# Will this change to a Trainium2 kernel pass its check?

The kernel runs 3 model parts in a row (gptneo, yuan, nllbd) on the 8 cores of one Trainium2 chip. It is written with Tile and Bass and kept as a source tree under src/, which a build step joins into one file. The check builds it, runs it in the instruction-level simulator with the race detector on, and compares the outputs with a reference. The source before the change passes.

## The change

~~~diff
--- a/src/gptneo/norm.py
+++ b/src/gptneo/norm.py
@@ -1,4 +1,4 @@
-from src.common import flip
+from src.common import flip, vectors
 from src.common.norm import row_stats
 from src.common.types import ALU
 from src.common.vectors import ROWS, first
@@ -10,8 +10,9 @@
     row_stats(core, mem["g_x"], 2048, 1e-5, small[:, 0:24], small[:, 24:26], small[:, 26:28], "g_norm", 0)
     dve.wait_ge(sem["g_norm"], 4)
     dve.tensor_scalar(xn, mem["g_x"], small[:, 24:25], small[:, 27:28], ALU.subtract, ALU.mult).then_inc(sem["g_xn"], 1)
+    vectors.turn(core)
     pe.wait_ge(sem["g_xn"], 1)
-    for eng in (pe, act, dve):
+    for eng in (act, dve):
         eng.wait_ge(sem["vec"], 3)
     gain, bias = (mem["vec"][:, first(ROWS, n) :][:, 0:16] for n in ("gptneo_g_m", "gptneo_b_m"))
     flip.blocks(core, xn, mem["g_hT"], gain, bias, "g_tp", "g_hTa", "g_hTv")
--- a/src/main.py
+++ b/src/main.py
@@ -15,12 +15,10 @@
     nc = tc.nc
     core = Core(tc, ins, schedule.SEMS)
     mem = core.mem
-    with tc.tile_critical(name="front"):
-        schedule.front(core)
     with exchange.opened(core, schedule.SLOTS) as cc:
         core.open(cc, schedule.SLOTS)
-        with tc.tile_critical(name="rest"):
-            schedule.rest(core)
+        with tc.tile_critical(name="stack"):
+            schedule.run(core)
     nc.sync.dma_start(outs[0][:, :], mem["y0"].rearrange("p r f -> p (r f)"))
     for c in range(2):
         half = outs[1][:, 1024 * c : 1024 * c + 1024].rearrange("p (r f) -> p r f", r=8)
--- a/src/nllbd/plan.py
+++ b/src/nllbd/plan.py
@@ -1,19 +1,21 @@
+from src.common.exchange import ARRIVED
 SEMS = ["n_rows", "n_rowe", "n_mem", "n_meme", "n_pay", "n_payt", "n_paye", "n_payc", "n_stat", "n_u", "n_post"]
 SEMS += ["n_flip", "n_flipe", "n_sc", "n_max", "n_exp", "n_prob", "n_pt", "n_pte", "n_mix", "n_mixe", "n_x", "n_xc", "n_xs"]
 SEMS += ["n_ht", "n_hid", "n_dn", "n_dna", "n_dnv", "n_y2", "n_y2e"]
 SITES = ("a", "c", "m")
 SLOTS = [f"n_pay_{s}" for s in SITES] + ["n_mix_a", "n_mix_c", "n_parts", "n_y2_all"]
-W_QKV, W_O, W_CK, W_CV, MEM, W_CQ, W_CO, W_UP, W_DOWN = 29, 32, 33, 34, 35, 36, 37, 38, 39
+W_QKV, W_O, W_CQ, MEM, W_CK, W_CV, W_CO, W_UP, W_DOWN = 29, 32, 33, 34, 35, 36, 37, 38, 39
 WIDTH = {"a": 384, "c": 128, "m": 512}
 COL = {"a": 0, "c": 384, "m": 512}
 BIAS = {"a": "nllbd_b_q", "c": "nllbd_b_cq", "m": "nllbd_b_up"}
 def stream(core):
     mem, ins = core.mem, core.ins
     by_row = lambda n: ins["nllbd_" + n][:, :].rearrange("(r p) n -> p r n", p=128)
-    done = [("y_proj", 2)]
-    loads = [(mem["n_w_qkv"][:, :, 128 * i : 128 * i + 128], by_row("w_" + n), done) for i, n in enumerate("qkv")]
-    loads += [(mem["n_w_" + n], by_row("w_" + n), done) for n in ("o", "ck", "cv")]
-    loads += [(mem["n_mem"], ins["nllbd_mem"][:, :].rearrange("(c p) d -> p c d", p=128), [("y_sc", 32)])]
-    loads += [(mem["n_w_" + n], by_row("w_" + n), done) for n in ("cq", "co")]
-    return loads + [(mem["n_w_" + n], by_row("w_" + n), [("y_sc", 32)]) for n in ("up", "down")]
+    after = lambda slot: [(slot, ARRIVED)]
+    loads = [(mem["n_w_qkv"][:, :, 128 * i : 128 * i + 128], by_row("w_" + n), after("y_mix1")) for i, n in enumerate("qkv")]
+    loads += [(mem["n_w_" + n], by_row("w_" + n), after("n_pay_a")) for n in ("o", "cq")]
+    loads += [(mem["n_mem"], ins["nllbd_mem"][:, :].rearrange("(c p) d -> p c d", p=128), after("n_pay_a"))]
+    loads += [(mem["n_w_" + n], by_row("w_" + n), after("n_pay_a")) for n in ("ck", "cv")]
+    loads += [(mem["n_w_" + n], by_row("w_" + n), after("n_pay_c")) for n in ("co", "up")]
+    return loads + [(mem["n_w_down"], by_row("w_down"), after("n_pay_m"))]
 
--- a/src/schedule.py
+++ b/src/schedule.py
@@ -8,17 +8,15 @@
 from src.yuan import plan as yuan
 SEMS = consts.NAMES + stream.RING_NAMES + vectors.NAMES + gptneo.SEMS + yuan.SEMS + nllbd.SEMS
 SLOTS = exchange.SLOTS + gptneo.SLOTS + yuan.SLOTS + nllbd.SLOTS
-def front(core):
+def run(core):
     gptneo.load_input(core)
     vectors.load(core)
-    stream.issue(core, gptneo.stream(core)[: gptneo.DOWN], 0)
+    loads = gptneo.stream(core)
+    stream.issue(core, loads, 0)
+    stream.issue(core, loads + yuan.stream(core, core.nc.sync.partition_id()) + nllbd.stream(core), len(loads))
     consts.build(core)
-    vectors.turn(core)
+    pid = core.nc.gpsimd.partition_id()
     norm.run(core)
-def rest(core):
-    pid = core.nc.gpsimd.partition_id()
-    loads = gptneo.stream(core) + yuan.stream(core, core.nc.sync.partition_id()) + nllbd.stream(core)
-    stream.issue(core, loads, gptneo.DOWN)
     gptneo.own_input(core, pid)
     vectors.own_gains(core, pid)
     consts.build_late(core)
--- a/src/yuan/plan.py
+++ b/src/yuan/plan.py
@@ -1,4 +1,5 @@
 import concourse.bass as bass
+from src.common.exchange import ARRIVED
 SEMS = ["y_kt", "y_kta", "y_ktv", "y_norm", "y_tp", "y_hTa", "y_hTv", "y_proj", "y_rot", "y_qkv", "y_q", "y_qe", "y_sn", "y_sc"]
 SEMS += ["y_qx", "y_soft", "y_exp", "y_pn", "y_mx", "y_mix", "y_out", "y_y1", "y_res"]
 SLOTS = ["y_mix0", "y_mix1", "y_y1_all"]
@@ -19,5 +20,6 @@
     for c in range(2):
         cols = ins["yuan_w_o"][:, bass.ds(pid * 128 + 1024 * c, 128)].rearrange("(k p) n -> p k n", p=128)
         w_o.append((mem["y_w_o"][:, :, c, :], cols, [("y_proj", 2)]))
+    w[0][2].append(("g_y0_all", ARRIVED))
     return k[:2] + w + k[2:] + v[:4] + w_o + v[4:]
 
~~~

## Review

The change merges two critical sections, moves vectors.turn into norm.run, drops pe's wait on vec, and re-gates the weight stream on ARRIVED. What does src/schedule.py issue and in which order?

~~~text
$ cat -n src/schedule.py | sed -n '1,70p'
1	from src.common import consts, exchange, stream, vectors
2	from src.gptneo import down, norm, reduce, up
3	from src.gptneo import plan as gptneo
4	from src.nllbd import attend, ffn, prepare, residual, sources
5	from src.nllbd import norm as norms
6	from src.nllbd import plan as nllbd
7	from src.yuan import keys, output, project, rotary, scores, softmax, values
8	from src.yuan import plan as yuan
9	SEMS = consts.NAMES + stream.RING_NAMES + vectors.NAMES + gptneo.SEMS + yuan.SEMS + nllbd.SEMS
10	SLOTS = exchange.SLOTS + gptneo.SLOTS + yuan.SLOTS + nllbd.SLOTS
11	def front(core):
12	    gptneo.load_input(core)
13	    vectors.load(core)
14	    stream.issue(core, gptneo.stream(core)[: gptneo.DOWN], 0)
15	    consts.build(core)
16	    vectors.turn(core)
17	    norm.run(core)
18	def rest(core):
19	    pid = core.nc.gpsimd.partition_id()
20	    loads = gptneo.stream(core) + yuan.stream(core, core.nc.sync.partition_id()) + nllbd.stream(core)
21	    stream.issue(core, loads, gptneo.DOWN)
22	    gptneo.own_input(core, pid)
23	    vectors.own_gains(core, pid)
24	    consts.build_late(core)
25	    up.run(core)
26	    vectors.spread_turns(core)
27	    down.run(core)
28	    reduce.send_parts(core)
29	    keys.transpose(core, range(0, 8))
30	    reduce.run(core)
31	    output.residual(core, pid)
32	    keys.transpose(core, range(8, 12))
33	    project.run(core)
34	    rotary.turn(core)
35	    keys.transpose(core, range(12, 16))
36	    rotary.flip(core)
37	    rotary.expand(core, 0)
38	    scores.new(core)
39	    for n in range(16, 32):
40	        scores.cached(core, 0, [2 * n - 32, 2 * n - 31])
41	        keys.transpose(core, [n])
42	    rotary.expand(core, 1)
43	    softmax.run(core, 0)
44	    scores.cached(core, 1, range(32))
45	    values.run(core, 0, range(4))
46	    values.send(core, 0)
47	    softmax.run(core, 1)
48	    values.run(core, 1, range(3))
49	    output.part(core, 0)
50	    values.run(core, 1, [3])
51	    values.send(core, 1)
52	    prepare.row(core, 0, 0)
53	    output.part(core, 1)
54	    output.finish(core)
55	    decode(core)
56	def decode(core):
57	    mem = core.mem
58	    norms.send(core, 0, mem["y1_own"][:, 0:128], mem["y1_own"][:, 0:128])
59	    prepare.row(core, 0, 1)
60	    norms.project(core, 0)
61	    output.spread(core)
62	    attend.queries(core, 0)
63	    attend.run(core, 0)
64	    for c in range(3):
65	        sources.flip(core, c)
66	    residual.add(core, 0)
67	    norms.send(core, 1, mem["n_x"], mem["n_x_bf"])
68	    residual.keep(core, 0)
69	    prepare.row(core, 1, 0)
70	    prepare.row(core, 1, 1)
~~~

The change adds waits on slot semaphores and ARRIVED. Which files of src/ exist, so that the stream and vectors code can be opened?

~~~text
$ wc -l src/*
    1 src/NAME
  206 src/build.py
  122 src/common/arena.py
   17 src/common/consts.py
    9 src/common/core.py
    9 src/common/exchange.py
   25 src/common/flip.py
   25 src/common/memory.py
   13 src/common/norm.py
   10 src/common/stream.py
    5 src/common/types.py
   39 src/common/vectors.py
   24 src/gptneo/down.py
   17 src/gptneo/norm.py
   16 src/gptneo/plan.py
   23 src/gptneo/reduce.py
   24 src/gptneo/up.py
   28 src/main.py
   60 src/nllbd/attend.py
   48 src/nllbd/ffn.py
   43 src/nllbd/norm.py
   18 src/nllbd/plan.py
   25 src/nllbd/prepare.py
   30 src/nllbd/residual.py
   37 src/nllbd/sources.py
   83 src/schedule.py
   33 src/yuan/keys.py
   30 src/yuan/output.py
   22 src/yuan/plan.py
   30 src/yuan/project.py
   47 src/yuan/rotary.py
   20 src/yuan/scores.py
   42 src/yuan/softmax.py
   27 src/yuan/values.py
 1208 total
~~~

The schedule shows front and rest around line 11 to 55, with stream.issue at lines 14 and 21. How does stream.py order its loads and ring slots, and with which semaphores?

~~~text
$ cat -n src/common/stream.py | sed -n '1,10p'
1	RING = 8
2	RING_NAMES = [f"ring{i}" for i in range(RING)]
3	def issue(core, loads, start):
4	    sync = core.nc.sync
5	    for i, (dst, src, credits) in enumerate(loads[start:], start):
6	        if i >= RING:
7	            sync.wait_ge(core.sem[RING_NAMES[i % RING]], 16 * (i // RING))
8	        for name, value in credits:
9	            sync.wait_ge(core.sem[name], value)
10	        sync.dma_start(dst, src).then_inc(core.sem[RING_NAMES[i % RING]], 16)
~~~

The schedule calls vectors.load, turn, own_gains and spread_turns. Which engines run them and which counts of vec do they raise and wait for?

~~~text
$ cat -n src/common/vectors.py | sed -n '1,39p'
1	import concourse.bass as bass
2	NAMES = ["vrow", "brow", "vec", "gown"]
3	ROWS = {"gptneo_g_m": 16, "gptneo_b_m": 16, "yuan_g_a": 16}
4	ROWS |= {f"nllbd_{v}_{s}": 8 for s in "acm" for v in "gb"}
5	WIDTHS = {"gptneo_b_up": 1024, "gptneo_b_down": 256, "yuan_cos": 64, "yuan_sin": 64}
6	WIDTHS |= {f"nllbd_b_{n}": 512 if n == "up" else 128 for n in ("q", "k", "v", "cq", "up", "o", "co", "down", "ck", "cv")}
7	def first(table, name):
8	    names = list(table)
9	    return sum(table[n] for n in names[: names.index(name)])
10	def load(core):
11	    act, mem, ins, sem = core.nc.scalar, core.mem, core.ins, core.sem
12	    for n, rows in ROWS.items():
13	        at = first(ROWS, n)
14	        act.dma_start(mem["vrow"][at : at + rows, :], ins[n][:].rearrange("(r p) -> r p", p=128)).then_inc(sem["vrow"], 16)
15	    for n, width in WIDTHS.items():
16	        at = first(WIDTHS, n)
17	        src = ins[n][:, :] if n.startswith("yuan") else ins[n][:].unsqueeze(0)
18	        act.dma_start(mem["brow"][0:1, at : at + width], src).then_inc(sem["brow"], 16)
19	def turn(core):
20	    pe, dve, mem, sem = core.nc.tensor, core.nc.vector, core.mem, core.sem
21	    pe.wait_ge(sem["const"], 3)
22	    pe.wait_ge(sem["vrow"], 16 * len(ROWS))
23	    pe.transpose(mem["vec_p"], mem["vrow"][0:96, :], mem["ident"][0:96, 0:96]).then_inc(sem["vec"], 1)
24	    dve.wait_ge(sem["vec"], 1)
25	    dve.tensor_copy(mem["vec"], mem["vec_p"]).then_inc(sem["vec"], 1)
26	    dve.tensor_copy(mem["vec_bf"], mem["vec_p"]).then_inc(sem["vec"], 1)
27	def spread_turns(core):
28	    pe, dve, mem, sem = core.nc.tensor, core.nc.vector, core.mem, core.sem
29	    at = first(WIDTHS, "yuan_cos")
30	    pe.wait_ge(sem["brow"], 16 * len(WIDTHS))
31	    pe.matmul(mem["cs_p"], mem["ones"][0:1, :], mem["brow"][0:1, at : at + 128], start=True, stop=True).then_inc(sem["vec"], 1)
32	    dve.wait_ge(sem["vec"], 4)
33	    dve.tensor_copy(mem["cs"].rearrange("p a b -> p (a b)"), mem["cs_p"]).then_inc(sem["vec"], 1)
34	def own_gains(core, pid):
35	    pool, mem, sem = core.nc.gpsimd, core.mem, core.sem
36	    pool.wait_ge(sem["vec"], 3)
37	    for i, s in enumerate("acm"):
38	        x = pool.tensor_copy(mem["gown"][:, i : i + 1], mem["vec"][:, bass.ds(pid + first(ROWS, f"nllbd_g_{s}"), 1)])
39	    x.then_inc(sem["gown"], 1)
~~~

The schedule showed yuan.stream joined after gptneo.stream. What are its loads, their order and waits before the change?

~~~text
$ cat -n src/yuan/plan.py | sed -n '1,22p'
1	import concourse.bass as bass
2	SEMS = ["y_kt", "y_kta", "y_ktv", "y_norm", "y_tp", "y_hTa", "y_hTv", "y_proj", "y_rot", "y_qkv", "y_q", "y_qe", "y_sn", "y_sc"]
3	SEMS += ["y_qx", "y_soft", "y_exp", "y_pn", "y_mx", "y_mix", "y_out", "y_y1", "y_res"]
4	SLOTS = ["y_mix0", "y_mix1", "y_y1_all"]
5	K0, W_QKV, K0B, K1, V0, W_O, V1 = 8, 10, 13, 15, 19, 23, 25
6	BANKS = 32
7	def cache(core, which, chunk):
8	    src = core.ins[f"yuan_{which}_past"][:, :, :, :].rearrange("(n l) h (s j) e -> (l h s) n (j e)", l=2, j=4)
9	    dst = core.mem[f"y_{which}{chunk // 4}"]
10	    return dst[:, 8 * (chunk % 4) : 8 * (chunk % 4) + 8, :], src[:, 8 * chunk : 8 * chunk + 8, :]
11	def stream(core, pid):
12	    mem, ins = core.mem, core.ins
13	    w = [(mem["y_w_qkv"][:, :, i, :], ins[f"yuan_w_{n}"][:, :].rearrange("(k p) n -> p k n", p=128), []) for i, n in enumerate("qkv")]
14	    k = [(*cache(core, "k", c), []) for c in range(8)]
15	    k[4][2].append(("g_up", 2))
16	    v = [(*cache(core, "v", c), []) for c in range(8)]
17	    v[0][2].append(("g_dn", 4))
18	    w_o = []
19	    for c in range(2):
20	        cols = ins["yuan_w_o"][:, bass.ds(pid * 128 + 1024 * c, 128)].rearrange("(k p) n -> p k n", p=128)
21	        w_o.append((mem["y_w_o"][:, :, c, :], cols, [("y_proj", 2)]))
22	    return k[:2] + w + k[2:] + v[:4] + w_o + v[4:]
~~~

Dropped PE wait on vec 3: which PSUM bank does vec_p hold?

~~~text
$ cat -n src/common/arena.py | sed -n '80,122p'
80	    "x_own": (R8 + 38 * KB, (256,), BF),
81	    "vrow": (R8 + 38 * KB + 512, (128,), BF),
82	    "mask": (R8 + 38 * KB + 768, (128,), BF),
83	    "ident": (R8 + 39 * KB, (128,), BF),
84	    "ones": (R8 + 39 * KB + 256, (128,), BF),
85	    "cs": (R8 + 39 * KB + 512, (2, 64), BF),
86	    "vec": (R8 + 40 * KB, (96,), F32),
87	    "vec_bf": (R8 + 40 * KB + 384, (96,), BF),
88	    "small": (R8 + 40 * KB + 576, (40,), F32),
89	    "half": (R8 + 40 * KB + 736, (1,), F32),
90	    "gown": (R8 + 40 * KB + 768, (3,), F32),
91	}
92	SBUF = REGIONS | GPTNEO | YUAN | NLLBD | KEPT
93	PSUM = {
94	    "vec_p": (0, (96,), BF),
95	    "cs_p": (7, (128,), F32),
96	    **{f"t{i}": (i, (4, 128), BF) for i in range(4)},
97	    **{f"g_dn{i}": (i, (2, 256), F32) for i in range(4)},
98	    **{f"g_up{i}": (4 + i, (4, 128), F32) for i in range(2)},
99	    "g_y0": (6, (256,), F32),
100	    **{f"y_kt{i}": ((4, 5, 7)[i], (2, 512), BF) for i in range(3)},
101	    "y_qk": (6, (4, 2, 64), F32),
102	    "y_v": (0, (256,), F32),
103	    "y_tp": (1, (6, 128), BF),
104	    "y_sn": (1, (2, 128), F32),
105	    "y_pn": (1, (128,), F32),
106	    **{f"y_sc{i}": (2 + i, (4, 4, 32), F32) for i in range(2)},
107	    **{f"y_mx{i}": ((0, 6)[i], (128,), F32) for i in range(2)},
108	    "y_y1": (2, (256,), F32),
109	    "n_u": (0, (512,), F32),
110	    "n_mx": (0, (128,), F32),
111	    "n_payp": (1, (128,), BF),
112	    "n_tp": (1, (2, 128), BF),
113	    "n_htp": (1, (4, 128), BF),
114	    **{f"n_sc{h}": (2 + h, (384,), F32) for h in range(2)},
115	    **{f"n_dn{h}": (2 + h, (512,), F32) for h in range(2)},
116	    **{f"n_pt{h}": (4 + h, (3, 128), BF) for h in range(2)},
117	    "n_rowp": (6, (512,), F32),
118	    "n_memp": (6, (8, 128), BF),
119	    "n_memk": (6, (384,), F32),
120	    "n_memv": (6, (3, 128), F32),
121	    "n_y": (7, (128,), F32),
122	}
~~~

Hazards now named: vec_p overwritten in PSUM before the copy; vec count 3 met by other increments; PE or sync blocked by arrival gates. What does flip.blocks write and wait for?

~~~text
$ cat -n src/common/flip.py | sed -n '1,25p'
1	from src.common.types import ACT, ALU
2	def blocks(core, x, out, gain, bias, tp, by_act, by_dve):
3	    pe, act, dve, mem, sem = core.nc.tensor, core.nc.scalar, core.nc.vector, core.mem, core.sem
4	    for q in range(4):
5	        bank = mem[f"t{q}"]
6	        for j in range(4):
7	            k = 4 * q + j
8	            i = pe.transpose(bank[:, j, :], x[:, 128 * k : 128 * k + 128], mem["ident"])
9	        i.then_inc(sem[tp], 1)
10	        if q % 2 == 0:
11	            act.wait_ge(sem[tp], q + 1)
12	        else:
13	            dve.wait_ge(sem[tp], q + 1)
14	        for j in range(4):
15	            k = 4 * q + j
16	            scale = gain[:, k : k + 1]
17	            if q % 2 == 0 and bias is not None:
18	                i = act.activation(out[:, k, :], bank[:, j, :], ACT.Identity, bias=bias[:, k : k + 1], scale=scale)
19	            elif q % 2 == 0:
20	                i = act.activation(out[:, k, :], bank[:, j, :], ACT.Copy, scale=scale)
21	            elif bias is not None:
22	                i = dve.tensor_scalar(out[:, k, :], bank[:, j, :], scale, bias[:, k : k + 1], ALU.mult, ALU.add)
23	            else:
24	                i = dve.tensor_scalar(out[:, k, :], bank[:, j, :], scale, None, ALU.mult)
25	        i.then_inc(sem[by_act if q % 2 == 0 else by_dve], 1)
~~~

vec_p and t0 both lie in bank 0; the old loop in gptneo/norm.py made PE wait for vec 3 before flip.blocks. Load 10 now waits for g_y0_all, and schedule line 29 runs keys.transpose for 0 to 7 before reduce.run. Which cache chunks and ring counts does keys.py wait for there?

~~~text
$ cat -n src/yuan/keys.py | sed -n '1,33p'
1	from src.common.stream import RING, RING_NAMES
2	from src.yuan.plan import K0, K0B, K1
3	def emptied_by_dve(n):
4	    return 2 * (n // 3) + (1 if n % 3 == 0 else 2)
5	def load_of(chunk):
6	    return K0 + chunk if chunk < 2 else K0B + chunk - 2
7	def transpose(core, banks):
8	    nc, mem, sem = core.nc, core.mem, core.sem
9	    pe, act, dve = nc.tensor, nc.scalar, nc.vector
10	    for n in banks:
11	        if n % 4 == 0:
12	            i = load_of(n // 4)
13	            pe.wait_ge(sem[RING_NAMES[i % RING]], 16 * (i // RING + 1))
14	        if n >= 3:
15	            if n % 3 == 1:
16	                pe.wait_ge(sem["y_kta"], n // 3)
17	            else:
18	                pe.wait_ge(sem["y_ktv"], emptied_by_dve(n - 3))
19	        elif n == 2:
20	            pe.wait_ge(sem["vec"], 5)
21	        ps = mem[f"y_kt{n % 3}"]
22	        for g in (2 * n, 2 * n + 1):
23	            for j in range(4):
24	                at = slice(128 * j, 128 * j + 128)
25	                i = pe.transpose(ps[:, g % 2, at], mem[f"y_k{g // 32}"][:, g % 32, at], mem["ident"])
26	        i.then_inc(sem["y_kt"], 1)
27	        out = mem[f"y_k{n // 16}"][:, 2 * n % 32 : 2 * n % 32 + 2, :]
28	        eng = act if n % 3 == 1 else dve
29	        eng.wait_ge(sem["y_kt"], n + 1)
30	        if n % 3 == 1:
31	            act.copy(out, ps).then_inc(sem["y_kta"], 1)
32	        else:
33	            dve.tensor_copy(out, ps).then_inc(sem["y_ktv"], 1)
~~~

keys 0 to 7 need chunks 0 and 1, loads 8 and 9, ahead of the gated load 10. The g_y0_all gate depends on the gather. What does reduce.py wait for, and on which engines, before g_y0_all is sent?

~~~text
$ cat -n src/gptneo/reduce.py | sed -n '1,23p'
1	from src.common.vectors import WIDTHS, first
2	from src.common.exchange import ARRIVED, gather, scatter
3	def send_parts(core):
4	    sem, pool = core.sem, core.nc.gpsimd
5	    pool.wait_ge(sem["g_pa"], 2)
6	    pool.wait_ge(sem["g_pv"], 2)
7	    scatter(core, core.mem["g_got"], core.mem["g_part"], "g_parts", "sent", "R p S f -> S p R f", None)
8	def run(core):
9	    nc, mem, sem = core.nc, core.mem, core.sem
10	    pe, dve, pool = nc.tensor, nc.vector, nc.gpsimd
11	    acc, y0_own, y0 = mem["g_y0"], mem["y0_own"], mem["y0"]
12	    pe.wait_ge(sem["g_own"], 1)
13	    at = first(WIDTHS, "gptneo_b_down")
14	    pe.matmul(acc, mem["ident"], mem["x_own"], start=True, stop=False)
15	    pe.matmul(acc, mem["ones"][0:1, :], mem["brow"][0:1, at : at + 256], start=False, stop=False)
16	    pe.wait_ge(sem["g_parts"], ARRIVED)
17	    for r in range(8):
18	        i = pe.matmul(acc, mem["ident"], mem["g_got"][:, r], start=False, stop=r == 7)
19	    i.then_inc(sem["g_y0p"], 1)
20	    dve.wait_ge(sem["g_y0p"], 1)
21	    dve.tensor_copy(y0_own, acc).then_inc(sem["g_y0"], 1)
22	    pool.wait_ge(sem["g_y0"], 1)
23	    gather(core, y0, y0_own, "g_y0_all", "sent", "R p f -> S p R f")
~~~

The vec count may be raised by spread_turns after up.run. What does up.run make PE wait for first?

~~~text
$ cat -n src/gptneo/up.py | sed -n '1,24p'
1	from src.common.stream import RING, RING_NAMES
2	from src.common.types import ACT
3	from src.common.vectors import WIDTHS, first
4	from src.gptneo.plan import UP
5	def run(core):
6	    nc, mem, sem = core.nc, core.mem, core.sem
7	    pe, act = nc.tensor, nc.scalar
8	    w, hT, hidT = mem["g_w_up"], mem["g_hT"], mem["g_hidT"]
9	    pe.wait_ge(sem["brow"], 16 * len(WIDTHS))
10	    at = first(WIDTHS, "gptneo_b_up")
11	    for m in range(8):
12	        pe.matmul(mem[f"g_up{m // 4}"][:, m % 4, :], mem["brow"][0:1, at + 128 * m : at + 128 * m + 128], mem["ones"][0:1, :], start=m % 4 == 0, stop=False, skip_group_check=True)
13	    for c in range(4):
14	        pe.wait_ge(sem["g_hTv" if c % 2 else "g_hTa"], c // 2 + 1)
15	        pe.wait_ge(sem[RING_NAMES[(UP + c) % RING]], 16 * ((UP + c) // RING + 1))
16	        for b in range(2):
17	            for k in range(4 * c, 4 * c + 4):
18	                for m in range(4 * b, 4 * b + 4):
19	                    i = pe.matmul(mem[f"g_up{b}"][:, m % 4, :], w[:, k, 128 * m : 128 * m + 128], hT[:, k, :], start=False, stop=k == 15, skip_group_check=True)
20	            if c == 3:
21	                i.then_inc(sem["g_up"], 1)
22	    for b in range(2):
23	        act.wait_ge(sem["g_up"], b + 1)
24	        act.activation(hidT[:, 4 * b : 4 * b + 4, :], mem[f"g_up{b}"], ACT.Gelu_apprx_tanh).then_inc(sem["g_hid"], 1)
~~~

Does the check report DVE's vec_p reads against PE's t0 writes in bank 0?

## Verdict

1. The change puts vectors.turn after the g_xn producer in gptneo/norm.py, drops PE's wait for vec 3, merges the critical sections and re-gates loads.
2. vec_p (arena.py line 94) and t0 (line 96) both start in bank 0. PE writes vec_p (vectors.py line 23); DVE reads it twice (lines 25, 26). flip.py line 8 lets PE write t0. Before, PE's wait for vec 3 ordered this.
3. Now PE waits only for g_xn 1, raised by the DVE instruction ahead of both copies. vec 3 holds ACT and DVE, not PE, and flip.py gives PE no wait. The copies and t0's transposes are unordered on overlapping bytes: a data race.
4. Vec count: spread_turns' PE increment follows up.run, whose g_hTa and g_hTv waits follow ACT's and DVE's vec 3. The vec count hazard is closed.
5. g_y0_all gate: keys.transpose 0 to 7 needs loads 8 and 9, ahead of load 10; reduce.py reads no later load. No cycle there.
6. The race of step 3 weighs most.

Forecast: data race.

## The check

~~~text
tile_stack_gptneo_yuan_nllbd.py: 32 modules, 1036 lines
E   concourse.bass_interp.WorkerRaceCondition: Worker process crashed during simulation: 1 (exit code 1), 2 (exit code 1), 3 (exit code 1), 4 (exit code 1), 5 (exit code 1), 6 (exit code 1), 7 (exit code 1)
E   Worker 1 raised bass_rust.PsumBankConflict: PSUM bank conflict (core 0): DVE READ(bank0) and the earlier PE WRITE(bank0) both use PSUM bank 0, partitions 0-31, and nothing orders them: the earlier instruction is PE instruction #2 and engine DVE is only synchronized with PE instructions through #1. Two engines may not access one 2048-byte PSUM bank within the same 32-partition quadrant at the same time, reads included and whether or not their bytes overlap (here partitions 0-127 on PE and 0-127 on DVE): the bank is one single-ported RAM per partition and the hardware does not arbitrate. On trn2 the NEFF runs to completion and NRT reports TRAINIUM_NC_ERROR_TYPE_PSUM_COLLISION (NRT_EXEC_COMPLETED_WITH_ERR, code 1004), a colliding read can return corrupted data and a colliding Activation or DVE write is mostly dropped; measured for every pairing of a PE write, an Activation read or write and a DVE read or write in one block, clean across quadrants and across banks. Order the two with a semaphore wait, or put them on different banks. (neuron-cc's scheduler fences such pairs, in a pass
E   Prior Instruction I-280 :  PE Matmult wait:S[g_xn]>=1 out=[dt.bfloat16@bank0_set:[[1024, 128], [1, 128]]] in=[dt.bfloat16@timed_kernel/ident_241_set:[[128, 128], [1, 128]], dt.bfloat16@timed_kernel/g_xn_254_set:[[2048, 128], [1, 128]]] start_tensor_calc=True stop_tensor_calc=True is_transpose=True tile_size=(128, 128) tile_position=(0, 0)  layer=timed_kernel
E   Current Instruction I-273 : DVE TensorCopy wait:S[vec]>=1 out=[dt.float32@timed_kernel/vec_272_set:[[96, 128], [1, 96]]] in=[dt.bfloat16@bank0_set:[[1024, 128], [1, 96]]]  update:S[vec]++1 layer=timed_kernel
E   Prior WRITE AP: PhysicalAccessPattern(ap=[[1024, 128], [1, 128]], offset=0, dtype=dt.bfloat16, dynamic_ap_info=None, memref='bank0', memsetref='bank0_set', shape_register=None, bass_ap=None)
E   Current READ AP: PhysicalAccessPattern(ap=[[1024, 128], [1, 96]], offset=0, dtype=dt.bfloat16, dynamic_ap_info=None, memref='bank0', memsetref='bank0_set', shape_register=None, bass_ap=None)
E   Prior Instruction Traceback:
E     File "test_sim_stack_gptneo_yuan_nllbd.py", line 1161, in test_tile_stack_gptneo_yuan_nllbd
E       _rtest()
E     File "test_sim_stack_gptneo_yuan_nllbd.py", line 867, in test_tile_stack_gptneo_yuan_nllbd
E       _ret = tile_stack_gptneo_yuan_nllbd_kernel(tc, ins, outs)
E     File "src/main.py:21, in tile_stack_gptneo_yuan_nllbd_kernel
E       schedule__run(core)
E     File "src/schedule.py:19, in schedule__run
E       gptneo_norm__run(core)
E     File "src/gptneo/norm.py:18, in gptneo_norm__run
E       common_flip__blocks(core, xn, mem["g_hT"], gain, bias, "g_tp", "g_hTa", "g_hTv")
E     File "src/common/flip.py:8, in common_flip__blocks
E       i = pe.transpose(bank[:, j, :], x[:, 128 * k : 128 * k + 128], mem["ident"])
E   Current Instruction Traceback:
E     File "test_sim_stack_gptneo_yuan_nllbd.py", line 1161, in test_tile_stack_gptneo_yuan_nllbd
E       _rtest()
E     File "test_sim_stack_gptneo_yuan_nllbd.py", line 867, in test_tile_stack_gptneo_yuan_nllbd
E       _ret = tile_stack_gptneo_yuan_nllbd_kernel(tc, ins, outs)
E     File "src/main.py:21, in tile_stack_gptneo_yuan_nllbd_kernel
E       schedule__run(core)
E     File "src/schedule.py:19, in schedule__run
E       gptneo_norm__run(core)
E     File "src/gptneo/norm.py:13, in gptneo_norm__run
E       common_vectors__turn(core)
E     File "src/common/vectors.py:25, in common_vectors__turn
E       dve.tensor_copy(mem["vec"], mem["vec_p"]).then_inc(sem["vec"], 1)
E   (The other workers' errors are in this exception's `raised`, and on stderr.)
1 failed
~~~

## Finding the cause

The run reported DVE's read of bank 0 at vectors.py line 25 against PE's write at flip.py line 8, as PsumBankConflict. Does PE's wait for vec 3, put back before flip.blocks, cure it and leave the later hazards quiet?

The message names PE Matmult I-280 (flip.py line 8, the first transpose into t0), waiting only for g_xn 1, and DVE TensorCopy I-273 (vectors.py line 25), reading vec_p. arena.py places vec_p and t0 both in bank 0. The changed norm.py has DVE raise g_xn, then run the two copies of vec_p. PE transposes vec_p, then waits for g_xn 1, which DVE raises ahead of both copies, so PE can write bank 0 while DVE reads it. Both copies raise vec to 3. The change removed pe from the loop of vec 3 waits in norm.py, so nothing holds PE until the copies end.

~~~diff
--- a/src/gptneo/norm.py
+++ b/src/gptneo/norm.py
@@ -12,7 +12,7 @@
     dve.tensor_scalar(xn, mem["g_x"], small[:, 24:25], small[:, 27:28], ALU.subtract, ALU.mult).then_inc(sem["g_xn"], 1)
     vectors.turn(core)
     pe.wait_ge(sem["g_xn"], 1)
-    for eng in (act, dve):
+    for eng in (pe, act, dve):
         eng.wait_ge(sem["vec"], 3)
     gain, bias = (mem["vec"][:, first(ROWS, n) :][:, 0:16] for n in ("gptneo_g_m", "gptneo_b_m"))
     flip.blocks(core, xn, mem["g_hT"], gain, bias, "g_tp", "g_hTa", "g_hTv")
~~~

The PsumBankConflict on bank 0 should go, since PE then waits for both copies; vec 3 needs no later PE work, so no new cycle arises. The check likely passes, with the count in ARRIVED unread and the re-gated loads as the remaining risk.

~~~text
tile_stack_gptneo_yuan_nllbd.py: 32 modules, 1036 lines
Relative error of output 0 in the simulator: 2.730e-03
Relative error of output 1 in the simulator: 3.998e-03
Relative error of output 2 in the simulator: 6.300e-03
1 passed
~~~

## Why

vec_p and t0 share PSUM bank 0 (arena.py). Two edits meet in gptneo/norm.py: vectors.turn now stands after the DVE instruction that raises g_xn, and PE loses its wait for vec 3. Before, DVE's two copies out of vec_p preceded g_xn in program order, and PE waited for vec 3 as well. Afterwards PE, released by g_xn 1, wrote t0 (flip.py line 8) unordered with the copy at vectors.py line 25; the first run raised PsumBankConflict on bank 0. With turn still moved, restoring PE's wait passed. No run dropped that wait with turn in its old place.

Here, t0 followed vec_p in bank 0 without conflict when PE first waited for vec 3, reached with the last copy out of vec_p, and conflicted when PE waited only for g_xn, raised ahead of both copies.

Read before the verdict: src/schedule.py:1-70, src/common/stream.py:1-10, src/common/vectors.py:1-39, src/yuan/plan.py:1-22, src/common/arena.py:80-122, src/common/flip.py:1-25, src/yuan/keys.py:1-33, src/gptneo/reduce.py:1-23, src/gptneo/up.py:1-24.
